# Will this change to a Trainium2 kernel pass its check?

The kernel runs 3 model parts in a row (bertl, olmo1, exaone) on the 8 cores of one Trainium2 chip. It is written with Tile and Bass and kept as a source tree under src/, which a build step joins into one file. The check builds it, runs it in the instruction-level simulator with the race detector on, and compares the outputs with a reference. The source before the change passes.

## The change

~~~diff
--- a/src/bertl/ffn.py
+++ b/src/bertl/ffn.py
@@ -3,7 +3,7 @@
 from src.common import norms
 from src.common.banks import emptied, hold, keep_warm, turn, work
 from src.common.exchange import PAIR, to_peer
-from src.common.kit import ACT, ALU
+from src.common.kit import ACT, ALU, copy
 from src.common.stream import fetched, rows_view, slot
 def up(k, who):
     x = k.t[("h1", "h1_peer")[who]]
@@ -58,8 +58,7 @@
         engine = (k.act, k.dve)[z]
         engine.wait_ge(k.ready[b], r + 1)
         dst, src = k.t["y_part"][:, 4 * z : 4 * z + 4, :], k.bank[b][:, : 4 * TOK].rearrange("p (m c) -> p m c", m=4)
-        copy = k.act.copy(dst, src) if z == 0 else k.dve.tensor_copy(dst, src)
-        copy.then_inc(k.free[b])
+        copy(k, engine, dst, src).then_inc(k.free[b])
         k.pool.wait_ge(k.free[b], r + 1)
     to_peer(k, k.t["y_peer"][:].rearrange("p m c -> p (m c)"), k.t["y_part"][:].rearrange("p m c -> p (m c)"), "r_b_y")
     k.dve.wait_ge(k.sem("b_x1n"), 8)
--- a/src/bertl/plan.py
+++ b/src/bertl/plan.py
@@ -10,8 +10,7 @@
 T_ATT = T_OWN + 1
 T_NEXT = T_ATT + 12
 T_DOWN = T_NEXT + 3
-T_KEYS = T_DOWN + 2
-T_ROWS = T_KEYS + 4
+T_ROWS = T_DOWN + 2
 T_END = T_ROWS + 1
 L_MIX = 0
 L_NORM_A = L_MIX + 2
--- a/src/common/kit.py
+++ b/src/common/kit.py
@@ -14,6 +14,8 @@
         if name not in self.named:
             self.named[name] = self.tc.alloc_semaphore(name, fresh=name.startswith("r_"))
         return self.named[name]
+def copy(k, engine, out, src):
+    return k.act.copy(out, src) if engine is k.act else k.dve.tensor_copy(out, src)
 def over_tiles(ap, n):
     p, f = ap.shape
     return ap.unsqueeze(1).to_broadcast([p, n, f])
--- a/src/exaone/final.py
+++ b/src/exaone/final.py
@@ -1,5 +1,5 @@
 from src.common.banks import emptied, half_words, turn
-from src.common.kit import ALU
+from src.common.kit import ALU, copy
 from src.exaone.config import GM
 from src.exaone.project_out import normed
 from src.order import base
@@ -19,8 +19,7 @@
         engine = (k.act, k.dve)[z]
         engine.wait_ge(k.ready[b], r + 1)
         out, src = k.t["y2_rows"][:, z * 1024 : z * 1024 + 1024], half_words(k, b)[:16, :]
-        copy = k.act.copy(out, src) if z == 0 else k.dve.tensor_copy(out, src)
-        copy.then_inc(k.free[b])
+        copy(k, engine, out, src).then_inc(k.free[b])
     for z in range(2):
         k.pool.wait_ge(*emptied(k, turn, base("fin_rows", ring=1) + z))
     k.pool.sem_inc(k.sem("y2_done"), 1)
--- a/src/exaone/keys.py
+++ b/src/exaone/keys.py
@@ -1,28 +1,19 @@
-from src.bertl import plan as first
 from src.common.banks import half_words, turn
+from src.common.kit import copy
 from src.common.stream import fetched, slot
 from src.olmo1 import plan as before
 from src.order import base
-def early(k, j):
-    transposes(k, j, first.T_KEYS + j - 4)
-    if j == 4:
-        k.act.wait_ge(k.sem("pair_sent"), 32)
-    copy(k, j, first.T_KEYS + j - 4, k.act)
 def run(k, j):
-    transposes(k, j, base("keys", j, ring=1))
-    copy(k, j, base("keys", j, ring=1), (k.act, k.dve)[j % 2])
-def transposes(k, j, u):
-    b, r = turn(u)
+    b, r = turn(base("keys", j, ring=1))
     s = slot(k, before.N_KEYS + j // 4).rearrange("p (b a d) -> p b a d", b=8, a=8)
     fetched(k, k.pe, before.N_KEYS + j // 4)
     k.pe.wait_ge(k.free[b], r)
-    for half in range(2):
-        for a in range(8):
-            last = k.pe.transpose(half_words(k, b)[half * 64 : half * 64 + 64, a * 128 : a * 128 + 128], s[:, j % 4 * 2 + half, a, :], k.tab["ident"])
+    for a in range(8):
+        for half in range(2):
+            out = half_words(k, b)[half * 64 : half * 64 + 64, a * 128 : a * 128 + 128]
+            last = k.pe.transpose(out, s[:, j % 4 * 2 + half, a, :], k.tab["ident"])
     last.then_inc(k.ready[b])
-def copy(k, j, u, engine):
-    b, r = turn(u)
+    engine = (k.act, k.dve)[j % 2]
     engine.wait_ge(k.ready[b], r + 1)
-    done = k.act.copy(k.t["kt"][:, j, :], half_words(k, b)) if engine is k.act else k.dve.tensor_copy(k.t["kt"][:, j, :], half_words(k, b))
-    done.then_inc(k.free[b])
+    copy(k, engine, k.t["kt"][:, j, :], half_words(k, b)).then_inc(k.free[b])
 
--- a/src/exaone/loads.py
+++ b/src/exaone/loads.py
@@ -1,4 +1,3 @@
-from src.bertl import plan as early
 from src.common.banks import filled, turn
 from src.common.constants import fetch_rows
 from src.common.stream import Load, block, slot
@@ -15,7 +14,7 @@
         out.append(Load([(v[:, :4], src[:, :4]), (v[:, 4:], src[:, 4:])], release[z]))
     return out
 def keys(k):
-    return cache(k, before.N_KEYS, tensors(k)["k_past"], [filled(k, turn, base("keys", 3, ring=1)), filled(k, turn, early.T_KEYS + 3)])
+    return cache(k, before.N_KEYS, tensors(k)["k_past"], [filled(k, turn, base("keys", j, ring=1)) for j in (3, 7)])
 def weight_loads(k):
     w = tensors(k)
     out = [block(k, plan.N_Q, w["w_q"], 16, 256, None)]
--- a/src/olmo1/attention.py
+++ b/src/olmo1/attention.py
@@ -1,5 +1,5 @@
 from src.common.banks import emptied, filled, half_words, hold, turn, work
-from src.common.kit import ACT, ALU, X
+from src.common.kit import ACT, ALU, X, copy
 from src.olmo1.qkv import AT
 from src.order import base
 FIRST = [0, 512, 896, 1152]
@@ -42,8 +42,7 @@
     for a in range(t + 1):
         at = FIRST[a] + (t - a) * 128
         dst, src = k.t["pt2"][:, j, at : at + 128], out[:, a * 128 : a * 128 + 128]
-        copy = k.act.copy(dst, src) if j == 0 else k.dve.tensor_copy(dst, src)
-    copy.then_inc(k.free[b])
+        copy(k, engine, dst, src).then_inc(k.free[b])
 def mix(k, half, j):
     b, r = hold(base("mix", half, j, ring=2))
     for t in (2 * half, 2 * half + 1):
--- a/src/olmo1/down.py
+++ b/src/olmo1/down.py
@@ -1,4 +1,5 @@
 from src.common.banks import emptied, work
+from src.common.kit import copy
 from src.common.exchange import CREDIT, SENT, scatter
 from src.common.stream import fetched, rows_view, slot
 from src.olmo1 import plan
@@ -19,8 +20,7 @@
     if t >= 1 and n < 2:
         engine.wait_ge(k.sem(f"o_sent{t - 1}"), 16)
     dst = k.t["part"][:, n * 512 : n * 512 + 512]
-    copy = k.act.copy(dst, k.bank[b]) if n % 2 == 0 else k.dve.tensor_copy(dst, k.bank[b])
-    copy.then_inc(k.free[b])
+    copy(k, engine, dst, k.bank[b]).then_inc(k.free[b])
     if n == 3:
         send(k, t)
 def send(k, t):
--- a/src/olmo1/fold.py
+++ b/src/olmo1/fold.py
@@ -1,5 +1,5 @@
 from src.common.banks import emptied, turn, work
-from src.common.kit import ALU
+from src.common.kit import ALU, copy
 from src.common.stream import fetched, rows_view, slot
 from src.olmo1 import plan
 from src.olmo1.config import GA
@@ -24,8 +24,7 @@
             engine = (k.act, k.dve)[i % 2]
             engine.wait_ge(k.ready[b], r + 1)
             dst, src = w[:, 2 * i : 2 * i + 2, :], k.bank[b].rearrange("p (a n) -> p a n", a=2)
-            copy = k.act.copy(dst, src) if i % 2 == 0 else k.dve.tensor_copy(dst, src)
-            copy.then_inc(k.free[b])
+            copy(k, engine, dst, src).then_inc(k.free[b])
 def ready(k, engine, z):
     for i in range(4):
         engine.wait_ge(*emptied(k, work, plan.W_FOLD + 4 * z + i))
--- a/src/olmo1/oproj.py
+++ b/src/olmo1/oproj.py
@@ -1,6 +1,6 @@
 from src.common.banks import emptied, hold, work
 from src.common.exchange import ARRIVED, scatter
-from src.common.kit import ALU
+from src.common.kit import ALU, copy
 from src.common.stream import fetched, rows_view, slot
 from src.olmo1 import plan
 from src.order import base
@@ -15,13 +15,12 @@
     for j in range(2):
         mm = k.pe.matmul(k.bank[b], k.t["mix2"][:, j, t * 128 : t * 128 + 128], w[:, j, n * 512 : n * 512 + 512], start=j == 0, stop=j == 1)
     mm.then_inc(k.ready[b])
-    engine = (k.act, k.dve, k.act, k.act)[n]
+    engine = (k.act, k.dve)[n % 2]
     engine.wait_ge(k.ready[b], r + 1)
     if t >= 2 and n < 2:
         engine.wait_ge(k.sem(f"o_mid_sent{t - 2}"), 16)
     dst = k.t[f"part_o{t % 2}"][:, n * 512 : n * 512 + 512]
-    copy = k.act.copy(dst, k.bank[b]) if n != 1 else k.dve.tensor_copy(dst, k.bank[b])
-    copy.then_inc(k.free[b])
+    copy(k, engine, dst, k.bank[b]).then_inc(k.free[b])
     if n == 3:
         send(k, t)
 def send(k, t):
--- a/src/order.py
+++ b/src/order.py
@@ -10,8 +10,8 @@
     return out + [("mix", 1, 0), ("mix", 1, 1)]
 def ops(t):
     return [("op", t, n) for n in range(4)]
-MIDDLE = attention() + ops(2) + ops(3) + [("sum", 0), ("sum", 1), ("mean", 0), ("scale", 0)]
-MIDDLE += [("sum", 2), ("sum", 3), ("mean", 1), ("keys", 0), ("keys", 1), ("scale", 1), ("keys", 2), ("keys", 3)]
+MIDDLE = attention() + ops(2) + ops(3) + [("sum", 0), ("keys", 4), ("sum", 1), ("mean", 0), ("keys", 5), ("scale", 0), ("keys", 6), ("sum", 2), ("sum", 3), ("mean", 1)]
+MIDDLE += [("keys", 7), ("scale", 1)] + [("keys", j) for j in range(4)]
 G = [[(z, 1, i) for z in ("gate", "up")] for i in range(8)]
 D = [[("down", t, n) for n in range(4)] for t in range(4)]
 LAST = [(z, 0, i) for i in range(8) for z in ("gate", "up")] + D[0] + D[1] + [("red", 0), ("hand_over",), *G[0], ("rows", 0), *G[1], G[2][0]]
--- a/src/schedule.py
+++ b/src/schedule.py
@@ -104,8 +104,6 @@
         b_ffn.up(k, who)
     for who in (PEER, OWN):
         b_ffn.down(k, who)
-    for j in range(4, 8):
-        e_keys.early(k, j)
     b_norm_m.run(k)
 def olmo1(k):
     o_handoff.run(k)
~~~

## Review

The diff moves then_inc(k.free[b]) inside the loop over a in src/olmo1/attention.py, where one increment stood after the loop. How many copies does that loop run for one bank, which engine issues them, and what wait precedes them in this function?

~~~text
$ cat -n src/olmo1/attention.py | sed -n '1,65p'
1	from src.common.banks import emptied, filled, half_words, hold, turn, work
2	from src.common.kit import ACT, ALU, X
3	from src.olmo1.qkv import AT
4	from src.order import base
5	FIRST = [0, 512, 896, 1152]
6	def scores(k, u):
7	    if u == 0:
8	        for n in ("rq0", "rk0", "rq1", "rk1", "v3"):
9	            k.pe.wait_ge(*emptied(k, work, AT[n]))
10	    t, j = u // 2, u % 2
11	    n = t * 128 + 128
12	    b, r = work(base("scores", u))
13	    ps = k.bank[b]
14	    k.pe.wait_ge(k.free[b], r)
15	    k.pe.matmul(ps[:, :n], k.t["q2"][:, j, t * 128 : n], k.t["k2"][:, j, :n], start=True, stop=False)
16	    k.pe.matmul(ps[:, n - 128 : n], k.tab["ident"], k.tab["causal"], start=False, stop=True).then_inc(k.ready[b])
17	    k.dve.wait_ge(k.ready[b], r + 1)
18	    k.dve.tensor_reduce(k.t["stat2"][:, 0, u : u + 1], ps[:, :n], X, ALU.max, negate=True).then_inc(k.sem("o_max"))
19	    k.act.wait_ge(k.sem("o_max"), u + 1)
20	    if u >= 4:
21	        k.act.wait_ge(*filled(k, turn, base("turned", u - 4, ring=1)))
22	    stat = k.t["stat2"]
23	    k.act.activation(k.t["p2"][:, u % 4, :n], ps[:, :n], ACT.Exp, bias=stat[:, 0, u : u + 1], accum_out=stat[:, 1, u : u + 1]).then_inc(k.free[b])
24	def weigh(k, u):
25	    n, stat = u // 2 * 128 + 128, k.t["stat2"]
26	    k.dve.wait_ge(*emptied(k, work, base("scores", u)))
27	    k.dve.reciprocal(stat[:, 2, u : u + 1], stat[:, 1, u : u + 1]).then_inc(k.sem("o_inv"))
28	    k.dve.wait_ge(k.sem("o_inv"), u + 1)
29	    p = k.t["p2"][:, u % 4, :n]
30	    k.dve.tensor_scalar(p, p, stat[:, 2, u : u + 1], None, ALU.mult).then_inc(k.sem("o_weighed"))
31	def turned(k, u):
32	    t, j = u // 2, u % 2
33	    b, r = turn(base("turned", u, ring=1))
34	    out = half_words(k, b)
35	    k.pe.wait_ge(k.sem("o_weighed"), u + 1)
36	    k.pe.wait_ge(k.free[b], r)
37	    for a in range(t + 1):
38	        last = k.pe.transpose(out[:, a * 128 : a * 128 + 128], k.t["p2"][:, u % 4, a * 128 : a * 128 + 128], k.tab["ident"])
39	    last.then_inc(k.ready[b])
40	    engine = (k.act, k.dve)[j]
41	    engine.wait_ge(k.ready[b], r + 1)
42	    for a in range(t + 1):
43	        at = FIRST[a] + (t - a) * 128
44	        dst, src = k.t["pt2"][:, j, at : at + 128], out[:, a * 128 : a * 128 + 128]
45	        copy = k.act.copy(dst, src) if j == 0 else k.dve.tensor_copy(dst, src)
46	    copy.then_inc(k.free[b])
47	def mix(k, half, j):
48	    b, r = hold(base("mix", half, j, ring=2))
49	    for t in (2 * half, 2 * half + 1):
50	        k.pe.wait_ge(*emptied(k, turn, base("turned", 2 * t + j, ring=1)))
51	    k.pe.wait_ge(k.free[b], r)
52	    last = 2 * half + 1
53	    for a in range(last + 1):
54	        skip = 128 if a == last else 0
55	        at = FIRST[a] + half * 256 - a * 128
56	        mm = k.pe.matmul(k.bank[b][:, skip:256], k.t["v2"][:, a, j * 128 : j * 128 + 128], k.t["pt2"][:, j, at + skip : at + 256], start=a == 0, stop=a == last)
57	    mm.then_inc(k.ready[b])
58	    k.act.wait_ge(k.ready[b], r + 1)
59	    k.act.copy(k.t["mix2"][:, j, half * 256 : half * 256 + 256], k.bank[b][:, :256]).then_inc(k.free[b])
~~~

The loop at lines 42-45 runs t+1 copies, on act for j == 0 and dve otherwise, behind ready[b] at r+1; the change gives t+1 increments of free[b] per turn, with t = u // 2. From the import at line 1: how do turn, emptied and work in src/common/banks.py turn a position into a count of free[b], and do banks overlap between rings?

~~~text
$ cat -n src/common/banks.py | sed -n '1,60p'
1	from src.common.kit import BF, F32
2	WORK, TURN, HOLD = (0, 1, 2, 3), (4, 5), (6, 7)
3	def work(u):
4	    return WORK[u % 4], u // 4
5	def turn(u):
6	    return TURN[u % 2], u // 2
7	def hold(u):
8	    return HOLD[u % 2], u // 2
9	def place(k):
10	    k.psum = k.nc.alloc_psum_tensor("psum", [128, 4096], F32)
11	    k.bank = [k.psum[:, b * 512 : b * 512 + 512] for b in range(8)]
12	    k.ready = [k.sem(f"ready{b}") for b in range(8)]
13	    k.free = [k.sem(f"free{b}") for b in range(8)]
14	def half_words(k, b):
15	    return k.bank[b].bitcast(BF)
16	def keep_warm(k, b, n):
17	    for _ in range(n):
18	        k.pe.matmul(k.bank[b], k.tab["ident"], k.t["tab"][:, :512], start=True, stop=True)
19	def filled(k, ring, u):
20	    b, r = ring(u)
21	    return k.ready[b], r + 1
22	def emptied(k, ring, u):
23	    b, r = ring(u)
24	    return k.free[b], r + 1
~~~

banks.py lines 2, 5-6 and 22-24 answer it: work, turn and hold use disjoint banks, and a turn at u counts one free increment per use, r = u // 2. For t >= 1 the loop over-counts. From the MIDDLE hunk in src/order.py: which positions do turned, keys and sum take in the ring, and how does base number them?

~~~text
$ cat -n src/order.py | sed -n '1,70p'
1	from src.olmo1 import plan
2	def attention():
3	    ops = [("op", t, n) for t in range(2) for n in range(4)]
4	    out = []
5	    for i in range(13):
6	        out += [("scores", i)] * (i < 8) + [("weigh", i - 1)] * (1 <= i < 9) + [("turned", i - 3)] * (3 <= i < 11)
7	        if i == 8:
8	            out += [("mix", 0, 0), ("mix", 0, 1)]
9	        out += ops[2 * (i - 9) : 2 * (i - 8)] if i > 8 else []
10	    return out + [("mix", 1, 0), ("mix", 1, 1)]
11	def ops(t):
12	    return [("op", t, n) for n in range(4)]
13	MIDDLE = attention() + ops(2) + ops(3) + [("sum", 0), ("sum", 1), ("mean", 0), ("scale", 0)]
14	MIDDLE += [("sum", 2), ("sum", 3), ("mean", 1), ("keys", 0), ("keys", 1), ("scale", 1), ("keys", 2), ("keys", 3)]
15	G = [[(z, 1, i) for z in ("gate", "up")] for i in range(8)]
16	D = [[("down", t, n) for n in range(4)] for t in range(4)]
17	LAST = [(z, 0, i) for i in range(8) for z in ("gate", "up")] + D[0] + D[1] + [("red", 0), ("hand_over",), *G[0], ("rows", 0), *G[1], G[2][0]]
18	LAST += [("project",), G[2][1], ("head_norm",), G[3][0], ("rotate",), G[3][1], ("score",), G[4][0], ("red", 1), G[4][1], ("weights",), ("rows", 1), ("mix3",)]
19	LAST += [*G[5], ("mixed",), ("o3",), *G[6], *G[7], D[2][0], ("x31",), D[2][1], ("x31_norm",), *D[2][2:], ("gu3",), D[3][0], ("d3",), *D[3][1:]]
20	LAST += [("red", 2), ("rows", 2), ("fin",), ("fin_norm",), ("red", 3), ("rows", 3), ("fin_rows",)]
21	ORDER = MIDDLE + LAST
22	USES = {"scores": (1, 0, 0), "weigh": (0, 0, 0), "turned": (0, 1, 0), "mix": (0, 0, 1), "op": (1, 0, 0), "sum": (1, 0, 0), "mean": (0, 0, 1), "scale": (0, 0, 1)}
23	USES |= {"keys": (0, 1, 0), "gate": (1, 0, 0), "up": (0, 0, 0), "down": (1, 0, 0), "red": (1, 0, 0), "rows": (0, 1, 0), "hand_over": (0, 0, 0)}
24	USES |= {"project": (2, 0, 0), "head_norm": (1, 0, 0), "rotate": (1, 0, 0), "score": (1, 0, 2), "weights": (0, 1, 0), "mix3": (2, 0, 0), "mixed": (1, 0, 0)}
25	USES |= {"o3": (1, 0, 0), "x31": (1, 0, 0), "x31_norm": (1, 0, 0), "gu3": (1, 0, 0), "d3": (1, 0, 0), "fin": (1, 0, 0), "fin_norm": (1, 0, 0), "fin_rows": (0, 2, 0)}
26	BASE = {}
27	_at = (plan.W_END, plan.T_END, plan.L_END)
28	for _step in ORDER:
29	    BASE[_step] = _at
30	    _at = tuple(x + y for x, y in zip(_at, USES[_step[0]]))
31	def base(*step, ring=0):
32	    return BASE[step][ring]
~~~

From the removed lines of keys.py and the hunk in src/exaone/loads.py: where do kt, pair_sent, N_KEYS, T_KEYS and T_ROWS stand across src/?

~~~text
$ grep -rnE '"kt"|pair_sent|N_KEYS|T_KEYS|T_ROWS|T_END|T_DOWN|T_NEXT' src
src/olmo1/plan.py:6:T_VEC = before.T_NEXT
src/olmo1/plan.py:8:T_END = before.T_END
src/olmo1/plan.py:12:N_KEYS = N_QKV + 3
src/olmo1/plan.py:13:N_O = N_KEYS + 2
src/bertl/rows.py:5:    b, r = turn(plan.T_ROWS)
src/bertl/rows.py:15:    b, r = turn(plan.T_ROWS)
src/bertl/plan.py:11:T_NEXT = T_ATT + 12
src/bertl/plan.py:12:T_DOWN = T_NEXT + 3
src/bertl/plan.py:13:T_KEYS = T_DOWN + 2
src/bertl/plan.py:14:T_ROWS = T_KEYS + 4
src/bertl/plan.py:15:T_END = T_ROWS + 1
src/bertl/ffn.py:37:    ring, u = ((hold, plan.L_DOWN), (turn, plan.T_DOWN))[who]
src/bertl/ffn.py:57:        b, r = turn(plan.T_DOWN + z)
src/schedule.py:129:    k.pool.wait_ge(k.sem("pair_sent"), 32)
src/common/arena.py:95:    "kt": (61440, [128, 8, 1024], BF),
src/common/exchange.py:22:        k.pool.remote_dma(out, src, remote_sem=k.sem(arrival), local_sem=k.sem("pair_sent"), pid=peer.peer_pid, routing_id=peer.peer_routing_id,
src/order.py:27:_at = (plan.W_END, plan.T_END, plan.L_END)
src/exaone/plan.py:3:T_VEC = early.T_NEXT + 2
src/exaone/loads.py:18:    return cache(k, before.N_KEYS, tensors(k)["k_past"], [filled(k, turn, base("keys", 3, ring=1)), filled(k, turn, early.T_KEYS + 3)])
src/exaone/softmax.py:20:                mm = k.pe.matmul(k.bank[b][32 * g : 32 * g + 32, :], q, k.t["kt"][:, 2 * g + jj, z * 512 : z * 512 + 512], start=jj == 0, stop=jj == 1)
src/exaone/keys.py:7:    transposes(k, j, first.T_KEYS + j - 4)
src/exaone/keys.py:9:        k.act.wait_ge(k.sem("pair_sent"), 32)
src/exaone/keys.py:10:    copy(k, j, first.T_KEYS + j - 4, k.act)
src/exaone/keys.py:16:    s = slot(k, before.N_KEYS + j // 4).rearrange("p (b a d) -> p b a d", b=8, a=8)
src/exaone/keys.py:17:    fetched(k, k.pe, before.N_KEYS + j // 4)
src/exaone/keys.py:26:    done = k.act.copy(k.t["kt"][:, j, :], half_words(k, b)) if engine is k.act else k.dve.tensor_copy(k.t["kt"][:, j, :], half_words(k, b))
~~~

order.py lines 13-14 and 23 put four turn uses for keys in MIDDLE and the grep puts kt at offset 61440 in src/common/arena.py line 95, with a pool wait on pair_sent at src/schedule.py line 129. From that arena line: which tiles share bytes 61440 to 77824?

~~~text
$ cat -n src/common/arena.py | sed -n '55,134p'
55	    "nt": (0, [128, 8, 8, 64], BF),
56	    "nord": (8192, [128, 8, 512], BF),
57	    "ab": (16384, [128, 2, 2, 512], BF),
58	    "diag_g": (18432, [128, 16, 128], BF),
59	    "q2": (20480, [128, 2, 512], BF),
60	    "k2": (22528, [128, 2, 512], BF),
61	    "v2": (24576, [128, 4, 256], BF),
62	    "p2": (26624, [128, 4, 512], BF),
63	    "pt2": (30720, [128, 2, 1280], BF),
64	    "n0": (53248, [128, 8, 64], F32),
65	    "n0_sq": (55296, [128, 8, 64], BF),
66	    "nb": (56320, [128, 8, 64], BF),
67	    "root2": (50176, [128, 2, 64], F32),
68	    "o_raw": (57856, [32, 128], BF),
69	    "trig_raw": (58112, [128, 2, 4, 2, 64], BF),
70	    "fsum": (60416, [128, 2, 96], F32),
71	    "stat2": (50688, [128, 3, 8], F32),
72	    "part_o0": (16384, [128, 2048], BF),
73	    "part_o1": (8192, [128, 2048], BF),
74	    "recv_o0": (39936, [128, 2048], BF),
75	    "recv_o1": (44032, [128, 2048], BF),
76	    "recv_o2": (61440, [128, 2048], BF),
77	    "recv_o3": (65536, [128, 2048], BF),
78	    "ht0": (0, [128, 8, 16, 32], BF),
79	    "ht1": (8192, [128, 8, 16, 32], BF),
80	    "hid2": (16384, [128, 8, 256], BF),
81	    "gate": (20480, [128, 2, 256], F32),
82	    "recv": (22528, [128, 2, 2048], BF),
83	    "part": (30720, [128, 2048], BF),
84	    "x2": (35840, [128, 16, 64], F32),
85	    "c2": (53248, [128, 2, 16, 32], F32),
86	    "sq2": (57344, [128, 2, 16, 32], BF),
87	    "hb": (59392, [128, 2, 16, 32], BF),
88	    "mix2": (48128, [128, 2, 512], BF),
89	    "rows_mine1": (8192, [128, 2, 512], BF),
90	    "y1t": (51200, [128, 4, 16, 16], BF),
91	    "rows0": (53248, [128, 2048], BF),
92	    "rows1": (57344, [128, 2048], BF),
93	    "rows2": (0, [128, 2048], BF),
94	    "rows3": (4096, [128, 2048], BF),
95	    "kt": (61440, [128, 8, 1024], BF),
96	    "ones_g": (77824, [128, 128], F32),
97	}
98	EXAONE = {
99	    "dup": (61440, [128, 2, 3, 128], F32),
100	    "cs_raw": (64512, [1, 2, 32], BF),
101	    "cs": (64640, [1, 2, 128], F32),
102	    "e_raw": (65664, [32, 128], BF),
103	    "gain_raw": (65920, [2, 2, 64], BF),
104	    "turn_sin": (66176, [128, 3, 128], F32),
105	    "x3e": (39936, [128, 8, 256], BF),
106	    "o3e": (44032, [128, 8, 256], BF),
107	    "qf": (48128, [128, 3, 16], F32),
108	    "qf_sq": (48320, [128, 48], F32),
109	    "root3": (48512, [128, 2, 48], F32),
110	    "qr": (48896, [128, 5, 16], BF),
111	    "qp": (49056, [128, 4, 2, 8, 4], BF),
112	    "stat3": (50688, [128, 8], F32),
113	    "vn": (51072, [16, 64], BF),
114	    "d3e": (61440, [128, 8, 256], BF),
115	    "p3": (65536, [128, 1024], BF),
116	    "pt3": (67584, [128, 8, 128], BF),
117	    "diag": (69632, [128, 4, 64], F32),
118	    "mix3": (72704, [128, 64], F32),
119	    "mix3e": (72960, [128, 4, 64], BF),
120	    "mt3": (73472, [128, 2, 16], BF),
121	    "sq3": (73536, [128, 16, 16], F32),
122	    "part3": (74560, [128, 16], F32),
123	    "t3": (74624, [128, 16, 16], F32),
124	    "x31": (75648, [128, 16, 16], F32),
125	    "x31b": (76672, [128, 16, 16], BF),
126	    "o3m": (77184, [128, 256], BF),
127	    "d3m": (65536, [128, 256], BF),
128	    "y2": (66048, [128, 16, 16], BF),
129	    "y2_rows": (68608, [16, 2048], BF),
130	    "gate3": (78336, [128, 4, 16], F32),
131	    "one_row": (67712, [1, 128], F32),
132	}
133	def kin(k, name):
134	    found, todo = {name}, [name]
~~~

The early loop is removed near line 107 of src/schedule.py. From that hunk: what runs between the first part and the MIDDLE list?

~~~text
$ cat -n src/schedule.py | sed -n '75,150p'
75	    olmo1(k)
76	    for step in ORDER:
77	        STEPS[step[0]](k, *step[1:])
78	    end(k)
79	def stream_loads(k, loads, pid):
80	    b_loads.fetch_block_rows(k, pid)
81	    stream.issue(k, loads, 0, 2)
82	    b_loads.fetch_own_rows(k, pid)
83	    stream.issue(k, loads, 2, 8)
84	    for arrival, first, last in (("r_b_mix", 8, 21), ("r_o_n", 21, 26), ("r_o_h1", 26, len(loads))):
85	        k.sp.wait_ge(k.sem(arrival), ARRIVED)
86	        stream.issue(k, loads, first, last)
87	def bertl(k):
88	    constants.make(k)
89	    b_turn_x.block_positions(k)
90	    b_qkv.project_qk(k)
91	    constants.to_columns(k, k.t["b_raw"], k.t["b_vec"], VEC_ROWS, "b_vec_in", 160, b_plan.T_VEC)
92	    b_qkv.project_v(k)
93	    b_qkv.copy_out(k)
94	    b_turn_x.own_positions(k)
95	    b_attention.run(k)
96	    b_oproj.exchange(k)
97	    constants.to_columns(k, k.t["o_raw"], k.t["o_vec"], 32, "o_vec_in", 32, o_plan.T_VEC)
98	    o_trig.run(k)
99	    e_setup.run(k)
100	    b_oproj.run(k)
101	    b_norm_a.run(k)
102	    o_fold.diagonals(k)
103	    for who in (OWN, PEER):
104	        b_ffn.up(k, who)
105	    for who in (PEER, OWN):
106	        b_ffn.down(k, who)
107	    for j in range(4, 8):
108	        e_keys.early(k, j)
109	    b_norm_m.run(k)
110	def olmo1(k):
111	    o_handoff.run(k)
112	    b_rows.run(k)
113	    o_fold.run(k)
114	    o_qkv.run(k)
115	    b_rows.send(k)
116	STEPS = {"scores": o_attention.scores, "weigh": o_attention.weigh, "turned": o_attention.turned, "mix": o_attention.mix, "op": o_oproj.run}
117	STEPS |= {"sum": o_oproj.add_up, "mean": o_norm_m.mean, "scale": o_norm_m.scale, "keys": e_keys.run}
118	STEPS |= {"gate": o_gate_up.gate, "up": o_gate_up.up, "down": o_down.run, "red": o_reduce.run, "rows": o_reduce.rows}
119	STEPS |= {"hand_over": e_query.hand_over, "project": e_query.project, "head_norm": e_query.head_norm, "rotate": e_query.rotate}
120	STEPS |= {"score": e_softmax.score, "weights": e_softmax.weights, "mix3": e_values.mix, "mixed": e_values.mixed}
121	STEPS |= {"o3": e_out.attention_part, "x31": e_out.sum_attention, "x31_norm": e_out.after_attention, "gu3": e_ffn.run}
122	STEPS |= {"d3": e_out.ffn_part, "fin": e_out.sum_ffn, "fin_norm": e_final.run, "fin_rows": e_final.rows}
123	def end(k):
124	    k.pool.wait_ge(k.sem("sent"), SENT + 16 * 3)
125	    k.pool.wait_ge(k.sem("credits_out"), 32)
126	    for t in range(4):
127	        k.pool.wait_ge(k.sem(f"o_mid_sent{t}"), 16)
128	        k.pool.wait_ge(k.sem(f"o_sent{t}"), 16)
129	    k.pool.wait_ge(k.sem("pair_sent"), 32)
130	    rows_sent(k, 1 + 4 * 4)
131	    k.pool.sem_inc(k.sem("end"), 1)
~~~

recv_o2 and recv_o3 (arena.py lines 76-77) lie under kt rows 0-3 (line 95), and order.py lists keys 0-3 after sum 2 and sum 3; keys 4-7 begin at 69632, above both. schedule.py lines 76-77 issue ORDER in sequence, without showing engines. From then_inc in the attention hunk: where does lib/concourse judge semaphore and data races?

~~~text
$ grep -rnE '[Ss]emaphore race|sem_race|SemaphoreRace|[Dd]ata race|DataRace|race_detect|RaceDetect|happens.before' lib/concourse
(library or docs, not printed)
~~~

The grep answers it: lib/concourse/race_detector.pyi, with SemaphoreRace at line 42 and the RaceDetector class at line 112, declares the detector. For t = 1 the loop gives two increments of one bank where PE waits for a count of one per use. What makes this detector call a semaphore race, and what a data race?

~~~text
$ cat -n lib/concourse/race_detector.pyi | sed -n '30,109p'
(library or docs, not printed)
~~~

From then_inc and wait_ge on free[b] in src/olmo1/attention.py: which rule do the docs give for a count that is exceeded, or that increments from different engines can reach?

~~~text
$ grep -rnE '[Ss]emaphore.*(race|overshoot|exceed|order|exact|skip)|(race|ambig).*[Ss]emaphore|wait_ge' docs
(library or docs, not printed)
~~~

race_detector.pyi lines 44-49 say unordered accesses of one PSUM bank and quadrant by two engines are reported; neither result showed the semaphore-race rule or one for exceeded counts. From SemaphoreRace at line 42 of that stub: which lines under docs describe a SemaphoreRace, or what a wait orders when increments exceed its value?

~~~text
$ grep -rnE 'SemaphoreRace|race detector|unordered (increment|update)|orders? (it|the wait|only) .*increment' docs
(library or docs, not printed)
~~~

Those docs lines showed no SemaphoreRace rule; the PSUM page forbids unordered accesses of one bank and quadrant by two engines. The other hazard is a block: loads.py now releases the two key blocks after keys 3 and 7, though keys 4-7 come first. From the import of slot and fetched out of src/common/stream.py: which engine waits for a release before issuing?

~~~text
$ cat -n src/common/stream.py | sed -n '1,60p'
1	from src.common.arena import SLOTS
2	class Load:
3	    def __init__(self, pieces, release):
4	        self.pieces, self.release = pieces, release
5	def slot(k, n):
6	    return k.t[f"slot{n % SLOTS}"]
7	def fetched(k, engine, n):
8	    engine.wait_ge(k.sem(f"full{n % SLOTS}"), 32 * (n // SLOTS + 1))
9	def rows_view(s, rows, cols):
10	    return s[:, : rows * cols].rearrange("p (m n) -> p m n", m=rows)
11	def block(k, n, source, rows, cols, release):
12	    v, src = rows_view(slot(k, n), rows, cols), source.rearrange("(m p) n -> p m n", p=128)
13	    half = rows // 2
14	    return Load([(v[:, :half], src[:, :half]), (v[:, half:], src[:, half:])], release)
15	def issue(k, loads, first, last):
16	    for n in range(first, last):
17	        if n >= SLOTS:
18	            k.sp.wait_ge(*loads[n - SLOTS].release)
19	        for view, src in loads[n].pieces:
20	            k.sp.dma_start(out=view, in_=src).then_inc(k.sem(f"full{n % SLOTS}"), 16)
~~~

stream.py lines 15-20 answer it: SP issues loads in index order behind each release, so a reload of the N_KEYS slot, after keys 3, already preceded that of N_KEYS+1; SLOTS itself is not shown. From the deleted pair_sent wait and the oproj hunk: where does y_part lie against kt rows 4-7, and who reads or signals recv_o, part_o and o_mid_sent?

~~~text
$ grep -rnE 'y_part|y_peer|recv_o|o_mid_sent|part_o|r_b_y|o_weighed|"mix", \(|mix_part|pair_sent' src
src/olmo1/norm_m.py:25:    k.pool.wait_ge(*((k.sem("o_mid_sent3"), 16) if half == 0 else (k.sem("r_o_h0"), ARRIVED)))
src/olmo1/attention.py:30:    k.dve.tensor_scalar(p, p, stat[:, 2, u : u + 1], None, ALU.mult).then_inc(k.sem("o_weighed"))
src/olmo1/attention.py:35:    k.pe.wait_ge(k.sem("o_weighed"), u + 1)
src/olmo1/gate_up.py:31:        k.dve.wait_ge(k.sem("o_mid_sent2"), 16)
src/olmo1/oproj.py:21:        engine.wait_ge(k.sem(f"o_mid_sent{t - 2}"), 16)
src/olmo1/oproj.py:22:    dst = k.t[f"part_o{t % 2}"][:, n * 512 : n * 512 + 512]
src/olmo1/oproj.py:30:    scatter(k, k.t[f"recv_o{t}"][:], k.t[f"part_o{t % 2}"][:], f"r_o_mid{t}", "R (S c) f -> S (R c) f", sent=f"o_mid_sent{t}")
src/olmo1/oproj.py:36:        mm = k.pe.matmul(k.bank[b][:, m * 16 : m * 16 + 16], k.t[f"recv_o{t}"][:, m * 128 : m * 128 + 128], k.tab["sum16"], start=True, stop=True)
src/bertl/ffn.py:60:        dst, src = k.t["y_part"][:, 4 * z : 4 * z + 4, :], k.bank[b][:, : 4 * TOK].rearrange("p (m c) -> p m c", m=4)
src/bertl/ffn.py:64:    to_peer(k, k.t["y_peer"][:].rearrange("p m c -> p (m c)"), k.t["y_part"][:].rearrange("p m c -> p (m c)"), "r_b_y")
src/bertl/ffn.py:66:    k.dve.wait_ge(k.sem("r_b_y"), PAIR)
src/bertl/ffn.py:67:    k.dve.tensor_tensor(k.t["x1n"][:], k.t["x1n"][:], k.t["y_peer"][:], ALU.add).then_inc(k.sem("b_x1n"))
src/schedule.py:127:        k.pool.wait_ge(k.sem(f"o_mid_sent{t}"), 16)
src/schedule.py:129:    k.pool.wait_ge(k.sem("pair_sent"), 32)
src/common/arena.py:50:    "y_peer": (12288, [128, 8, 96], BF),
src/common/arena.py:51:    "y_part": (68608, [128, 8, 96], BF),
src/common/arena.py:72:    "part_o0": (16384, [128, 2048], BF),
src/common/arena.py:73:    "part_o1": (8192, [128, 2048], BF),
src/common/arena.py:74:    "recv_o0": (39936, [128, 2048], BF),
src/common/arena.py:75:    "recv_o1": (44032, [128, 2048], BF),
src/common/arena.py:76:    "recv_o2": (61440, [128, 2048], BF),
src/common/arena.py:77:    "recv_o3": (65536, [128, 2048], BF),
src/common/exchange.py:22:        k.pool.remote_dma(out, src, remote_sem=k.sem(arrival), local_sem=k.sem("pair_sent"), pid=peer.peer_pid, routing_id=peer.peer_routing_id,
src/exaone/keys.py:9:        k.act.wait_ge(k.sem("pair_sent"), 32)
~~~

The grep answers it: y_part is at 68608 and 8*96*2 = 1536 bytes long, ending at 70144, so it overlaps kt row 4 from 69632 and recv_o3; the other pair_sent wait is Pool's at schedule.py line 129. oproj.py lines 21, 30 and 36 guard, scatter and read the parts. Open: whether the peer exchange orders that read. Does the early free count produce a race?

## Verdict

1. In attention.py lines 42-46 the change moves then_inc(free[b]) into the loop: t+1 increments per turn. banks.py lines 5-6 and 22-24 count one.
2. Before, PE's wait at line 36 covered every copy. Let C be a bank's count before turned 0 (or 1). Turned 0 gives C+1; turned 2 (t=1) gives C+2 after its first copy, C+3 after its second. Turned 4 waits for C+2, so its transposes may overwrite the bank under ACT's second copy.
3. order.py line 6 places scores 5, weigh 4, turned 2, and later scores 7, weigh 6, turned 4. o_weighed 5 and scores 7's bank wait reach back to activations 4 and 3, before turned 2's copies. Neither closes it. Mix (0, 0) also waits for C+2 before reading pt2.
4. The total is 1+2+3+4 = 10, not 4.
5. ready[b] is unchanged; the extra increments satisfy waits early, so they block nothing. Key reloads: SP's order (stream.py lines 15-20) already put the reload behind keys 3 first; no new block appears there.
6. recv_o2 and recv_o3 cover kt rows 0-3, placed after sum 3. y_part (68608-70144) overlaps row 4 (69632); with ACT's pair_sent wait gone, that stays open, likewise a data race.
7. Step 2 weighs most: likely an unordered PSUM access. SemaphoreRace's rule was not found; one engine makes those increments.

Forecast: data race.

## The check

~~~text
tile_stack_bertl_olmo1_exaone.py: 47 modules, 1791 lines
E   concourse.bass_interp.WorkerRaceCondition: Worker process crashed during simulation: 1 (exit code 1), 2 (exit code 1), 3 (exit code 1), 4 (exit code 1), 5 (exit code 1), 6 (exit code 1), 7 (exit code 1), 8 (exit code 1)
E   Worker 1 raised bass_rust.PsumBankConflict: PSUM bank conflict (core 0): PE WRITE(psum) and the earlier Activation READ(psum) both use PSUM bank 5, partitions 0-31, and nothing orders them: the earlier instruction is Activation instruction #116 and engine PE is only synchronized with Activation instructions through #115. Two engines may not access one 2048-byte PSUM bank within the same 32-partition quadrant at the same time, reads included and whether or not their bytes overlap (here partitions 0-127 on Activation and 0-127 on PE): the bank is one single-ported RAM per partition and the hardware does not arbitrate. On trn2 the NEFF runs to completion and NRT reports TRAINIUM_NC_ERROR_TYPE_PSUM_COLLISION (NRT_EXEC_COMPLETED_WITH_ERR, code 1004), a colliding read can return corrupted data and a colliding Activation or DVE write is mostly dropped; measured for every pairing of a PE write, an Activation read or write and a DVE read or write in one block, clean across quadrants and across banks. Order the two with a semaphore wait, or put them on different banks. (neuron-cc's schedul
E   Prior Instruction I-2946 : ACT TensorCopy out=[dt.bfloat16@timed_kernel/pt2_145_set+512:[[2560, 128], [1, 128]]] in=[dt.bfloat16@psum_set+5248:[[8192, 128], [1, 128]]]  update:S[free5]++1 layer=timed_kernel
E   Current Instruction I-2980 :  PE Matmult wait:S[free5]>=13 out=[dt.bfloat16@psum_set+5120:[[8192, 128], [1, 128]]] in=[dt.bfloat16@timed_kernel/tab_94_set:[[560, 128], [1, 128]], dt.bfloat16@timed_kernel/p2_144_set:[[2048, 128], [1, 128]]] start_tensor_calc=True stop_tensor_calc=True is_transpose=True tile_size=(128, 128) tile_position=(0, 0)  layer=timed_kernel
E   Prior READ AP: PhysicalAccessPattern(ap=[[8192, 128], [1, 128]], offset=5248, dtype=dt.bfloat16, dynamic_ap_info=None, memref='psum', memsetref='psum_set', shape_register=None, bass_ap=None)
E   Current WRITE AP: PhysicalAccessPattern(ap=[[8192, 128], [1, 128]], offset=5120, dtype=dt.bfloat16, dynamic_ap_info=None, memref='psum', memsetref='psum_set', shape_register=None, bass_ap=None)
E   Prior Instruction Traceback:
E     File "test_sim_stack_bertl_olmo1_exaone.py", line 1161, in test_tile_stack_bertl_olmo1_exaone
E       _rtest()
E     File "test_sim_stack_bertl_olmo1_exaone.py", line 867, in test_tile_stack_bertl_olmo1_exaone
E       _ret = tile_stack_bertl_olmo1_exaone_kernel(tc, ins, outs)
E     File "src/main.py:6, in tile_stack_bertl_olmo1_exaone_kernel
E       schedule__run(tc, ins, outs)
E     File "src/schedule.py:49, in schedule__run
E       schedule__body(k, pid)
E     File "src/schedule.py:77, in schedule__body
E       schedule__STEPS[step[0]](k, *step[1:])
E     File "src/olmo1/attention.py:45, in olmo1_attention__turned
E       common_kit__copy(k, engine, dst, src).then_inc(k.free[b])
E     File "src/common/kit.py:18, in common_kit__copy
E       return k.act.copy(out, src) if engine is k.act else k.dve.tensor_copy(out, src)
E   Current Instruction Traceback:
E     File "test_sim_stack_bertl_olmo1_exaone.py", line 1161, in test_tile_stack_bertl_olmo1_exaone
E       _rtest()
E     File "test_sim_stack_bertl_olmo1_exaone.py", line 867, in test_tile_stack_bertl_olmo1_exaone
E       _ret = tile_stack_bertl_olmo1_exaone_kernel(tc, ins, outs)
E     File "src/main.py:6, in tile_stack_bertl_olmo1_exaone_kernel
E       schedule__run(tc, ins, outs)
E     File "src/schedule.py:49, in schedule__run
E       schedule__body(k, pid)
E     File "src/schedule.py:77, in schedule__body
E       schedule__STEPS[step[0]](k, *step[1:])
E     File "src/olmo1/attention.py:38, in olmo1_attention__turned
E       last = k.pe.transpose(out[:, a * 128 : a * 128 + 128], k.t["p2"][:, u % 4, a * 128 : a * 128 + 128], k.tab["ident"])
E   (The other workers' errors are in this exception's `raised`, and on stderr.)
1 failed
~~~

## Finding the cause

The check answers the question of the verdict: PE's transpose, waiting for free5 >= 13, is not ordered behind ACT's copy that raises free5, on PSUM bank 5. Both stand in turned of src/olmo1/attention.py. Does one increment behind the last copy of each turn restore the order, and does any other race, such as one on y_part, appear then?

The message names PSUM bank 5: ACT's TensorCopy from attention.py line 45, which increments free5, and PE's transpose from line 38, which waits for free5 >= 13. PE is synchronized with Activation through #115, while the unordered copy is #116. The ring in src/common/banks.py counts one free increment per use of a bank, at r + 1. The change attached then_inc(k.free[b]) to every copy in the loop over a in turned, so a turn with t = 1 raises free5 twice. The first copy alone meets the count that the next turn on that bank waits for, and PE overwrites the bank while the second copy may still read it. The read offset 5248 is 128 bfloat16 elements past the write offset 5120, so this is the second copy, a = 1. Line 45 of the changed file set it off.

~~~diff
--- a/src/olmo1/attention.py
+++ b/src/olmo1/attention.py
@@ -42,7 +42,8 @@
     for a in range(t + 1):
         at = FIRST[a] + (t - a) * 128
         dst, src = k.t["pt2"][:, j, at : at + 128], out[:, a * 128 : a * 128 + 128]
-        copy(k, engine, dst, src).then_inc(k.free[b])
+        done = copy(k, engine, dst, src)
+    done.then_inc(k.free[b])
 def mix(k, half, j):
     b, r = hold(base("mix", half, j, ring=2))
     for t in (2 * half, 2 * half + 1):
~~~

The conflict on bank 5 should be gone, since each turn raises free once behind its last copy. The check likely passes; the remaining doubt is the read of y_part by the peer send, whose ACT wait on pair_sent the change removed and whose order was not read.

~~~text
tile_stack_bertl_olmo1_exaone.py: 47 modules, 1792 lines
Relative error of output 0 in the simulator: 3.034e-03
Relative error of output 1 in the simulator: 5.762e-03
Relative error of output 2 in the simulator: 8.779e-03
1 passed
~~~

## Why

In `turned` of src/olmo1/attention.py the change moved `then_inc(k.free[b])` into the loop over `a`, so a turn raised `free[b]` t+1 times, while `turn` and `emptied` in src/common/banks.py count one per use. At t = 1 the first copy alone brought `free5` to the count that the next turn on that bank waits for. The failing run names PE's transpose, waiting for `free5` >= 13, and ACT's copy #116, a read of PSUM bank 5, with PE synchronized only through #115. The patched run, with a single increment behind the loop and the rest of the change kept, passed.

In these runs, an increment on each of a turn's two copies left PE's next transpose on that bank unordered with the second copy, whereas one increment on the last copy held.

Read before the verdict: src/olmo1/attention.py:1-65, src/common/banks.py:1-60, src/order.py:1-70, src/common/arena.py:55-134, src/schedule.py:75-150, lib/concourse/race_detector.pyi:30-109, src/common/stream.py:1-60.
